# Will this change to a Trainium2 kernel pass its check?

The kernel runs 3 model parts in a row (pythia410, gru, glmedge) on the 8 cores of one Trainium2 chip. It is written with Tile and Bass and kept as a source tree under src/, which a build step joins into one file. The check builds it, runs it in the instruction-level simulator with the race detector on, and compares the outputs with a reference. The source before the change passes.

## The change

~~~diff
--- a/src/pythia410/attend.py
+++ b/src/pythia410/attend.py
@@ -13,30 +13,28 @@
             pairs.append((bank, pe.mark(pe.eng.matmul(bank.f32(n), m.qk[rows, h, ts], m.qk[rows, 2 + h, c * 512:c * 512 + n], start=True, stop=True))))
         for h, (bank, a) in enumerate(pairs):
             s, out = bank.f32(n), m.mx[:, j, h, c:c + 1]
-            dve.wait(a, m.nm_free[j], k.rest, before[h])
+            dve.wait(a, m.nm_free[j], m.nm_clear, k.rest, before[h])
             if c == 0 and not last:
                 b = dve.mark(dve.eng.tensor_reduce(out, s, axis=AX.X, op=ALU.max, negate=True))
             else:
                 first = m.mx[:, j, h, c - 1:c] if c else -FAR
                 mask = k.wide[:, 512 - n:512] if last else k.wide[:, 0:1].to_broadcast([P, n])
-                b = dve.mark(dve.eng.tensor_tensor_reduce(s, s, mask, -1.0, first, op0=ALU.add, op1=ALU.min, accum_out=m.nm[:, j, h:h + 1] if last else out))
+                b = dve.mark(dve.eng.tensor_tensor_reduce(s, s, mask, -1.0, first, op0=ALU.add, op1=ALU.min, accum_out=m.nm[:, j, 64 * (1 - h):64 * (1 - h) + 1] if last else out))
             bank.free = (b,)
             before[h] = m.nm_in[t] = b
         yield 0.03 + n * 0.0005
 def shift(L, m, k, ring, t):
     pe, dve, j, ts = L.pe, L.dve, t % 2, slice(t * P, (t + 1) * P)
     bank = ring.take(pe)
-    pe.wait(m.nm_in[t])
-    rows = [slice(64, 65), slice(0, 1)]
+    pe.wait(m.nm_in[t], m.nm_clear)
+    out = bank.bf16(BF16, P)[0:65, :]
+    m.nm_free[j] = a = pe.mark(turn(pe, out, m.nm[:, j, :], k.ident))
+    dve.wait(a, m.zeros_in)
     for h in range(2):
-        ins = turn(pe, bank.bf16(BF16, P)[rows[h], :], m.nm[:, j, h:h + 1], k.ident)
-    m.nm_free[j] = a = pe.mark(ins)
-    dve.wait(a)
-    for h in range(2):
-        ins = dve.eng.tensor_copy(m.qk[rows[h], h, ts], bank.bf16(BF16, P)[rows[h], :])
+        ins = dve.eng.tensor_copy(m.qk[0:1, 1, ts] if h else m.qk[64:65, 0, ts], out[0:1, :] if h else out[64:65, :])
     m.nm_in[t] = dve.mark(ins)
     bank.free = (m.nm_in[t],)
-    yield 0.14
+    yield 0.07
 def weights(L, m, k, ring, t):
     pe, act, ts = L.pe, L.act, slice(t * P, (t + 1) * P)
     for h in range(2):
@@ -45,7 +43,7 @@
             jn = min(4, t + 1 - j0)
             bank = ring.take(pe)
             s = bank.f32(jn, P)
-            pe.wait(m.nm_in[t], m.pick_in, k.rest)
+            pe.wait(m.nm_in[t], m.zeros_in, k.rest)
             for j in range(j0, j0 + jn):
                 ins = pe.eng.matmul(s[:, j - j0, :], m.qk[:, 2 + h, j * P:(j + 1) * P], m.qk[:, h, ts], start=True, stop=(j != t))
                 if j == t:
--- a/src/pythia410/loads.py
+++ b/src/pythia410/loads.py
@@ -1,7 +1,7 @@
 from src.common.names import P, bass
 from src.pythia410.config import CH
 def vectors(m, stream, i, part):
-    cols = ((("g_a", 0, 8), ("b_a", 8, 8)), (("g_m", 16, 8), ("b_m", 24, 8), ("b_up", 32, 4), ("b_o", 36, 1), ("b_down", 37, 1)))[part]
+    cols = ((("g_a", 0, 8), ("b_a", 8, 8)), (("g_m", 16, 8), ("b_m", 24, 8), ("b_up", 32, 4)), (("b_o", 36, 1), ("b_down", 37, 1)))[part]
     m.vec_in[part] = [stream.load(m.vecb[:, at:at + n], i[name].rearrange("(p k) -> p k", p=P)) for name, at, n in cols]
 def biases(m, stream, i):
     m.brow_in = [stream.load(m.brow[:, a, :], i[k].rearrange("(o p) -> o p", o=1)) for a, k in enumerate(("b_q", "b_k", "b_v"))]
--- a/src/pythia410/plan.py
+++ b/src/pythia410/plan.py
@@ -8,10 +8,10 @@
             ("vecb", (P, 38), BF16), ("vec", (P, 38), F32), ("cs", (P, 2, 8, NT), BF16), ("st", (P, 3, 2, 6), F32), ("mv", (P, 3, 2), F32), ("rs", (P, 3), F32),
             ("fr", (P, 2, 4, 16), F32), ("m4", (P, 2, 4, 4, 8), F32), ("qb", (P, 2, 4, 64), BF16),
             ("wdn", (P, 4, D), BF16), ("wo", (P, D), BF16), ("qk", (P, 4, T), BF16), ("va", (P, NT, 2, 65), BF16),
-            ("mx", (P, 2, 2, 4), F32), ("idle", (P, 1), F32), ("nm", (P, 2, 2), BF16), ("xs", (P, CHUNKS - 1, KT, 32), BF16, (0, 4)), ("pT", (P, 4, NT, P), BF16, (1, 5)), ("rc", (P, 2, 2), F32),
+            ("mx", (P, 2, 2, 4), F32), ("idle", (P, 1), F32), ("nm", (P, 2, 65), BF16), ("xs", (P, CHUNKS - 1, KT, 32), BF16, (0, 4)), ("pT", (P, 4, NT, P), BF16, (1, 5)), ("rc", (P, 2, 2), F32),
             ("mix", (P, 2, 2, 64), BF16), ("mixT", (P, 2, CH), BF16), ("hid", (P, 2, 4, CH), BF16),
             ("part", (P, CORES, CH), BF16, (1, 5)), ("recv", (P, CORES, CH), BF16),
-            ("xc", (P, NT, P), BF16), ("y0T", (P, CH), BF16), ("odd", (P, 4, P), BF16), ("rowsT", (P, 2, P), BF16),
+            ("xc", (P, NT, P), BF16), ("sum", (P, 4, P), F32), ("y0T", (P, CH), BF16), ("odd", (P, 4, P), BF16), ("rowsT", (P, 2, P), BF16),
             ("xg", (P, CORES, 512), BF16)]
 def place(arena, at):
     f, mid = arena.table("p", front(), at, (0, 4))
@@ -23,6 +23,6 @@
     m.xh_in, m.xh_done, m.x_in, m.xs_in, m.land_in, m.xT_in, m.xT_done, m.vec_in = {}, {}, {}, {}, {}, {0: [None] * 2}, {}, {}
     m.qb_free, m.qk_in, m.v_in, m.nm_in, m.nm_free, m.pT_in, m.pT_free = [None] * 2, {}, {}, {}, [None] * 2, {}, [None] * 4
     m.mix_free, m.mixT_in, m.mixT_free, m.hid_in, m.hid_free = [None] * 2, {}, [None] * 2, {}, [None] * 2
-    m.part_in, m.part_sent, m.mix_in, m.recv_in, m.y_read, m.rows_sent, m.xg_in = {}, [None] * 2, {}, {}, None, (), {}
+    m.part_in, m.part_sent, m.mix_in, m.recv_in, m.y_read, m.rows_sent, m.xg_in, m.sum_free = {}, [None] * 2, {}, {}, None, (), {}, None
     return m, mid, end
 
--- a/src/pythia410/prepare.py
+++ b/src/pythia410/prepare.py
@@ -3,20 +3,18 @@
 from src.common.pe import chain, turn
 from src.pythia410.config import KT, NT, T
 def zeros(L, m, k):
-    act = L.act
-    act.wait(k.rest)
+    pool = L.pool
     for i in range(4):
-        rows = slice(0, 64) if i % 2 else slice(64, P)
-        ins = act.eng.copy(m.qk[rows, i, :], k.wide[rows, 0:1].to_broadcast([64, T]))
-    m.zeros_in = act.mark(ins)
+        ins = pool.eng.memset(m.qk[0:64, i, :] if i % 2 else m.qk[64:P, i, :], 0.0)
+    pool.wait(pool.mark(ins))
+    for h in range(2):
+        ins = pool.eng.memset(m.qk[0:1, 3, :] if h else m.qk[64:65, 2, :], 1.0)
+    m.zeros_in = m.pick_in = pool.mark(ins)
 def constants(L, m, k):
+    m.nm_clear = L.pool.mark(L.pool.eng.memset(m.nm[:], 0.0))
     m.ones_in = L.pool.mark(L.pool.eng.memset(m.va[:, :, :, 64:65], 1.0))
-    L.act.wait(k.ready, m.zeros_in)
+    L.act.wait(k.ready)
     k.wide_in = L.act.mark(L.act.eng.copy(k.ident32[:], k.ident[:]))
-    for h in range(2):
-        row = slice(0, 1) if h else slice(64, 65)
-        ins = L.act.eng.copy(m.qk[row, 2 + h, :], k.ones[row, 0:1].to_broadcast([1, T]))
-    m.pick_in = L.act.mark(ins)
 def angles(L, m, k, ring):
     pe, dve = L.pe, L.dve
     bank = ring.take(pe)
@@ -45,7 +43,7 @@
 def up(L, m, ring):
     pe, dve = L.pe, L.dve
     dve.wait(*m.vec_in[1])
-    ready = dve.mark(dve.eng.tensor_copy(m.vec[:, 16:38], m.vecb[:, 16:38]))
+    ready = dve.mark(dve.eng.tensor_copy(m.vec[:, 16:36], m.vecb[:, 16:36]))
     bank = ring.take(pe)
     pe.wait(*m.vec_in[1], *m.wup_in)
     out = bank.f32(4)
@@ -54,7 +52,8 @@
     a = pe.mark(ins)
     dve.wait(a, ready)
     b = dve.mark(dve.eng.tensor_tensor(m.bup[:], out, m.vec[:, 32:36], op=ALU.add))
-    dve.eng.tensor_tensor(m.bout[:], m.vec[:, 36:37], m.vec[:, 37:38], op=ALU.add)
     bank.free = (b,)
     m.wup_ready = fold(L, [m.wup[:, j, :] for j in range(KT)], m.vec[:, 16:16 + KT], a, ready, act=2)
+    dve.wait(*m.vec_in[2])
+    dve.mark(dve.eng.tensor_tensor(m.bout[:], m.vecb[:, 36:37], m.vecb[:, 37:38], op=ALU.add))
 
--- a/src/pythia410/qkv.py
+++ b/src/pythia410/qkv.py
@@ -26,8 +26,8 @@
         for i in range(2):
             ins = turn(pe, tq[:, i, :], m.qb[:, j, 2 * i:2 * i + 2, :].rearrange("p h e -> p (h e)"), k.ident)
         m.qb_free[j] = b = pe.mark(ins)
-        act.wait(b, m.zeros_in)
-        dve.wait(b, m.zeros_in)
+        act.wait(b)
+        dve.wait(b)
         m.qk_in[t] = (act.mark(act.eng.copy(m.qk[0:64, 0:4:2, ts], tq[0:64])), dve.mark(dve.eng.tensor_copy(m.qk[64:P, 1:4:2, ts], tq[64:P])))
         bank.free = m.qk_in[t]
         yield 0.13
--- a/src/pythia410/total.py
+++ b/src/pythia410/total.py
@@ -1,25 +1,27 @@
-from src.common.names import ACT, ALU, BF16, CORES, P
-from src.common.pe import chain, turn
+from src.common.names import ALU, BF16, P
+from src.common.pe import turn
 def total(L, m, k, ring, X, Q, c, y0d):
-    pe, act, dve = L.pe, L.act, L.dve
+    pe, act, dve, pool = L.pe, L.act, L.dve, L.pool
     for j in range(2):
         t, ts = 2 * c + j, slice(j * P, (j + 1) * P)
         bank = ring.take(pe)
         s = bank.f32(P)
         pe.wait(m.xc_in)
-        pe.eng.matmul(s, m.xc[:, t, :], k.ident[:], start=True, stop=False)
-        pe.wait(m.recv_in[c][j])
-        a = pe.mark(chain(pe, s, [(k.ident[:], m.recv[:, i, ts]) for i in range(CORES)], first=False))
+        a = pe.mark(pe.eng.matmul(s, m.xc[:, t, :], k.ident[:], start=True, stop=True))
+        pool.wait(m.recv_in[c][j], m.sum_free)
+        b = pool.mark(pool.eng.tensor_tensor(m.sum[:], m.recv[:, 0:4, ts], m.recv[:, 4:8, ts], op=ALU.add))
+        for n in (2, 1):
+            pool.wait(b)
+            b = pool.mark(pool.eng.tensor_tensor(m.sum[:, 0:n], m.sum[:, 0:n], m.sum[:, n:2 * n], op=ALU.add))
+        dve.wait(a, b)
+        add = lambda out, cut: dve.mark(dve.eng.scalar_tensor_tensor(out, m.sum[:, 0, cut], m.bout[:], s[:, cut], op0=ALU.add, op1=ALU.add))
         if c < 4:
-            odd = slice(j * P // 2, (j + 1) * P // 2)
-            dve.wait(a)
-            o = dve.mark(dve.eng.tensor_scalar(m.odd[:, c, odd], s[:, 1:P:2], m.bout[:], None, op0=ALU.add))
-            m.xg_in[t], _ = X.odd.gather(m.xg[:, :, t * P // 2:(t + 1) * P // 2], m.odd[:, c, odd], "R p t -> S p R t", o)
-            act.wait(o)
-        act.wait(a, m.y_read)
-        y = act.mark(act.eng.activation(m.y0T[:, ts], s, ACT.Identity, bias=m.bout[:]))
+            o = add(m.odd[:, c, j * P // 2:(j + 1) * P // 2], slice(1, P, 2))
+            m.xg_in[t], _ = X.odd.gather(m.xg[:, :, t * P // 2:(t + 1) * P // 2], m.odd[:, c, j * P // 2:(j + 1) * P // 2], "R p t -> S p R t", o)
+        dve.wait(m.y_read)
+        y = m.sum_free = add(m.y0T[:, ts], slice(0, P))
         bank.free = (y,)
-        yield 0.6
+        yield 0.1
     bank = ring.take(pe)
     pe.wait(y)
     out = bank.bf16(BF16, 2, P)
--- a/src/schedule.py
+++ b/src/schedule.py
@@ -26,15 +26,15 @@
 def begin(w):
     L, S, Q, k, p, ring = w.L, w.S, w.Q, w.k, w.p, w.ring
     loads.own_tokens(p, S, w.pi, w.pid)
+    loads.vectors(p, S, w.pi, 1)
     loads.up_weights(p, S, w.pi)
-    loads.vectors(p, S, w.pi, 1)
+    loads.vectors(p, S, w.pi, 2)
     table(L, p, k)
     p.warmed = warm(L, ring, 3, p.xin[:, 1, 0:128], p.xin[:, 1, 0:512], *p.x_in[1])
     norm(L, p, k, 0)
     prepare.angles(L, p, k, ring)
     consts.rest(L, k)
     first(L, p, k, ring, 0)
-    prepare.zeros(L, p, k)
 def prepares(w):
     L, k, p, ring = w.L, w.k, w.p, w.ring
     prepare.qkv(L, p, k, ring)
@@ -42,6 +42,8 @@
     prepare.constants(L, p, k)
     yield 0.0
     prepare.up(L, p, ring)
+    yield 0.0
+    prepare.zeros(L, p, k)
     yield 0.0
 def others(w):
     L, k, v, g, e = w.L, w.k, w.v, w.g, w.e
@@ -142,7 +144,7 @@
     e_loads.out_weights(e, S, w.ei, p.xT_done[4])
     yield 0.0
 ORDER = (
-    ("L NPNPN FF N TP FF VV UU BB UU A O L BBBB T X",
+    ("L NPNPN FF N TPP FF VV UU BB UU A O L BBBB T X",
      "FF O BBBB UU B FF UU A XL BBBBBBBBBT",
      "VV O F BB F C BBBB UU FF BBBB C B UU A C LL BBBB G B GG BBBB",
      "X VVVV F B C B F M GGG C BBBBBBBB FF 0 T UU BBBB CO L B G BVB GG BVB 0 BVBBVBB",
@@ -151,7 +153,7 @@
      "G GG E 2 U C FF KK LL V C 1 U V 1 U V E U A B C 2 V G GG",
      "BBB EEE 2 BBB 1 V 2 KK LL 2 V EEEE G B GG 3 BBBBBB E KK L BB E BB 2 B E BB E 4 3 BB E E 3 BB 3 E 3 BB E E B 4 4 C 4 4"),
     ("CC EEE 3",),
-    ("W 4",),
+    ("4",),
 )
 def parts(w):
     chains = dict(P=prepares(w), N=norms(w.L, w.p, w.k, w.ring), F=fronts(w), V=maxima(w), U=ups(w), X=spreads(w), B=backs(w), C=close(w), T=late_sends(w), O=others(w), G=gru_steps(w), W=fillers(w), A=tables(w),
~~~

## Review

Nothing has been read yet besides the change itself. It moves the zero fill of qk to the pool engine, packs the negated maxima into a 65-column nm tile, and sums recv on the pool. This read asks how the order of chains P, V, F and W in src/schedule.py places these steps.

~~~text
$ cat -n src/schedule.py | sed -n '1,80p'
1	from src.common import consts
2	from src.common.weave import play
3	from src.glmedge import attend as e_attend
4	from src.glmedge import loads as e_loads
5	from src.glmedge import prepare as e_prepare
6	from src.glmedge import project as e_project
7	from src.glmedge.output import output
8	from src.gru import loads as g_loads
9	from src.gru import mlp as g_mlp
10	from src.gru import prepare as g_prepare
11	from src.gru import steps
12	from src.gru.config import GROUPS
13	from src.pythia410 import attend, loads, prepare
14	from src.pythia410.down import down
15	from src.pythia410.ln import first, norm, norms, send, spread, warm
16	from src.pythia410.qkv import qkv
17	from src.pythia410.total import total
18	from src.pythia410.up import table, up
19	def first_loads(w):
20	    p, S, Q = w.p, w.S, w.Q
21	    loads.angles(p, S, w.pi)
22	    loads.vectors(p, S, w.pi, 0)
23	    loads.biases(p, S, w.pi)
24	    loads.first_tokens(p, Q, w.pi)
25	    loads.qkv_weights(p, Q, w.pi)
26	def begin(w):
27	    L, S, Q, k, p, ring = w.L, w.S, w.Q, w.k, w.p, w.ring
28	    loads.own_tokens(p, S, w.pi, w.pid)
29	    loads.up_weights(p, S, w.pi)
30	    loads.vectors(p, S, w.pi, 1)
31	    table(L, p, k)
32	    p.warmed = warm(L, ring, 3, p.xin[:, 1, 0:128], p.xin[:, 1, 0:512], *p.x_in[1])
33	    norm(L, p, k, 0)
34	    prepare.angles(L, p, k, ring)
35	    consts.rest(L, k)
36	    first(L, p, k, ring, 0)
37	    prepare.zeros(L, p, k)
38	def prepares(w):
39	    L, k, p, ring = w.L, w.k, w.p, w.ring
40	    prepare.qkv(L, p, k, ring)
41	    yield 0.0
42	    prepare.constants(L, p, k)
43	    yield 0.0
44	    prepare.up(L, p, ring)
45	    yield 0.0
46	def others(w):
47	    L, k, v, g, e = w.L, w.k, w.v, w.g, w.e
48	    g_loads.vectors(v, w.S, w.gi, w.pid)
49	    e_loads.vectors(v, w.S, w.ei)
50	    yield 0.0
51	    e_prepare.tables(L, e)
52	    e_loads.angles(e, w.S, w.ei)
53	    yield 0.0
54	    v.turn(L, w.ring.take(L.pe), k.ident, k.ready)
55	    yield from g_prepare.state(L, g, v, k, w.ring)
56	    yield from e_prepare.rotation(L, e, k)
57	def fronts(w):
58	    for c in range(5):
59	        yield from qkv(w.L, w.p, w.k, w.ring, c)
60	def maxima(w):
61	    for t in range(10):
62	        yield from attend.peaks(w.L, w.p, w.k, w.ring, t)
63	def spreads(w):
64	    for c in range(1, 5):
65	        yield from spread(w.L, w.p, c)
66	def ups(w):
67	    for c in range(5):
68	        yield from up(w.L, w.p, w.k, w.ring, c)
69	def tables(w):
70	    while True:
71	        table(w.L, w.p, w.k)
72	        yield 0.0
73	def fillers(w):
74	    while True:
75	        warm(w.L, w.ring, 2, w.k.ident[:], w.k.wide[:], w.k.rest)
76	        yield 0.5
77	def backs(w):
78	    L, p, k, ring = w.L, w.p, w.k, w.ring
79	    for c in range(5):
80	        front = [(f, t) for f in (attend.shift, attend.weights) for t in (2 * c, 2 * c + 1)]
~~~

The chains are set out: zeros moves from begin to a fourth part of prepares, behind prepare.up. This read asks how play consumes the ORDER strings and where the W chain and the removed filler matter.

~~~text
$ cat -n src/schedule.py | sed -n '77,156p'
77	def backs(w):
78	    L, p, k, ring = w.L, w.p, w.k, w.ring
79	    for c in range(5):
80	        front = [(f, t) for f in (attend.shift, attend.weights) for t in (2 * c, 2 * c + 1)]
81	        for f, t in sorted(front, key=lambda x: x[1]) if c == 4 else front:
82	            yield from f(L, p, k, ring, t)
83	        for t in (2 * c, 2 * c + 1):
84	            yield from attend.mix(L, p, k, ring, t)
85	        yield from attend.turn_mix(L, p, k, ring, c)
86	        yield from down(L, p, ring, w.X, c)
87	def late_sends(w):
88	    for c in range(1, 5):
89	        send(w.p, w.X, c, w.p.land_in.get(c - 1), *(w.p.recv_in[0] if c == 4 else ()))
90	        yield 0.0
91	def close(w):
92	    for c in range(5):
93	        yield from total(w.L, w.p, w.k, w.ring, w.X, w.Q, c, w.y0d)
94	def gru_steps(w):
95	    for s in range(8):
96	        yield from steps.drive(w.L, w.g, w.p.xg, w.p.xg_in, s)
97	        yield from steps.step(w.L, w.g, w.v, w.X, s)
98	def gru_rows(w, n):
99	    L, g, k, ring = w.L, w.g, w.k, w.ring
100	    yield from g_mlp.project(L, g, w.v, ring, w.X, w.p.odd, n)
101	    yield from g_mlp.center(L, g, k, ring, n)
102	    yield from g_mlp.widen(L, g, k, ring, w.X, n)
103	    yield from g_mlp.narrow(L, g, k, ring, w.X, w.Q, w.y1d[n], n)
104	    if n == 0:
105	        yield from g_mlp.first(L, g, k, ring, w.X, w.e.yg[:])
106	def glm_keys(w):
107	    for q in range(6):
108	        yield from e_prepare.keys(w.L, w.e, w.k, w.ring, q)
109	def glm(w):
110	    L, e, k, ring = w.L, w.e, w.k, w.ring
111	    yield from e_project.rms(L, e, w.v, k, ring, w.pid, w.g.yg_in)
112	    yield from e_project.project(L, e, ring)
113	    yield from e_project.rotate(L, e, k, ring)
114	    yield from e_attend.scores(L, e, k, ring)
115	    yield from e_attend.soft(L, e, k, ring)
116	    yield from e_attend.mix(L, e, ring, w.X)
117	    yield from output(L, e, k, ring, w.X, w.Q, w.pid, w.y2d)
118	def later_loads(w):
119	    S, p, g, e = w.S, w.p, w.g, w.e
120	    S.longest = 512
121	    loads.down_weights(p, S, w.pi)
122	    yield 0.0
123	    S.ahead = 8
124	    S.lane.wait(p.land_in[1])
125	    loads.columns(p, S, w.pi, w.pid)
126	    g_loads.recurrent(g, S, w.gi, w.pid)
127	    yield 0.0
128	    S.ahead = 4
129	    g_loads.mlp(g, S, w.gi)
130	    yield 0.0
131	    for q in range(6):
132	        e_loads.keys(e, S, w.ei, q)
133	        yield 0.0
134	        if q == 1:
135	            e_loads.kv_weights(e, S, w.ei)
136	            e_loads.values(e, S, w.ei)
137	            yield 0.0
138	            e_loads.q_weights(e, S, w.ei, 0, *p.xT_in[4], p.xT_done[3])
139	            yield 0.0
140	            e_loads.q_weights(e, S, w.ei, 1)
141	            yield 0.0
142	    e_loads.out_weights(e, S, w.ei, p.xT_done[4])
143	    yield 0.0
144	ORDER = (
145	    ("L NPNPN FF N TP FF VV UU BB UU A O L BBBB T X",
146	     "FF O BBBB UU B FF UU A XL BBBBBBBBBT",
147	     "VV O F BB F C BBBB UU FF BBBB C B UU A C LL BBBB G B GG BBBB",
148	     "X VVVV F B C B F M GGG C BBBBBBBB FF 0 T UU BBBB CO L B G BVB GG BVB 0 BVBBVBB",
149	     "00 BB U 0 G U C GG A X LL BBBB 1 C BBBB 0 0 BBBB C"),
150	    ("B GGG 1 BBBB 1 BBBBB FF",
151	     "G GG E 2 U C FF KK LL V C 1 U V 1 U V E U A B C 2 V G GG",
152	     "BBB EEE 2 BBB 1 V 2 KK LL 2 V EEEE G B GG 3 BBBBBB E KK L BB E BB 2 B E BB E 4 3 BB E E 3 BB 3 E 3 BB E E B 4 4 C 4 4"),
153	    ("CC EEE 3",),
154	    ("W 4",),
155	)
156	def parts(w):
~~~

This read asks how peaks, shift, weights and the readers of qk, nm and mx wait for their tiles in src/pythia410/attend.py.

~~~text
$ cat -n src/pythia410/attend.py | sed -n '1,80p'
1	from src.common.names import ACT, ALU, AX, BF16, FAR, P
2	from src.common.pe import turn
3	from src.pythia410.config import SCALE
4	def peaks(L, m, k, ring, t):
5	    pe, dve, j, ts = L.pe, L.dve, t % 2, slice(t * P, (t + 1) * P)
6	    nk = (t + 1) * P
7	    n_c, before = -(-nk // 512), [None] * 2
8	    for c in range(n_c):
9	        n, last, pairs = min(512, nk - c * 512), c == n_c - 1, []
10	        for h in range(2):
11	            bank, rows = ring.take(pe), slice(64 * h, 64 * h + 64)
12	            pe.wait(*m.qk_in[t])
13	            pairs.append((bank, pe.mark(pe.eng.matmul(bank.f32(n), m.qk[rows, h, ts], m.qk[rows, 2 + h, c * 512:c * 512 + n], start=True, stop=True))))
14	        for h, (bank, a) in enumerate(pairs):
15	            s, out = bank.f32(n), m.mx[:, j, h, c:c + 1]
16	            dve.wait(a, m.nm_free[j], k.rest, before[h])
17	            if c == 0 and not last:
18	                b = dve.mark(dve.eng.tensor_reduce(out, s, axis=AX.X, op=ALU.max, negate=True))
19	            else:
20	                first = m.mx[:, j, h, c - 1:c] if c else -FAR
21	                mask = k.wide[:, 512 - n:512] if last else k.wide[:, 0:1].to_broadcast([P, n])
22	                b = dve.mark(dve.eng.tensor_tensor_reduce(s, s, mask, -1.0, first, op0=ALU.add, op1=ALU.min, accum_out=m.nm[:, j, h:h + 1] if last else out))
23	            bank.free = (b,)
24	            before[h] = m.nm_in[t] = b
25	        yield 0.03 + n * 0.0005
26	def shift(L, m, k, ring, t):
27	    pe, dve, j, ts = L.pe, L.dve, t % 2, slice(t * P, (t + 1) * P)
28	    bank = ring.take(pe)
29	    pe.wait(m.nm_in[t])
30	    rows = [slice(64, 65), slice(0, 1)]
31	    for h in range(2):
32	        ins = turn(pe, bank.bf16(BF16, P)[rows[h], :], m.nm[:, j, h:h + 1], k.ident)
33	    m.nm_free[j] = a = pe.mark(ins)
34	    dve.wait(a)
35	    for h in range(2):
36	        ins = dve.eng.tensor_copy(m.qk[rows[h], h, ts], bank.bf16(BF16, P)[rows[h], :])
37	    m.nm_in[t] = dve.mark(ins)
38	    bank.free = (m.nm_in[t],)
39	    yield 0.14
40	def weights(L, m, k, ring, t):
41	    pe, act, ts = L.pe, L.act, slice(t * P, (t + 1) * P)
42	    for h in range(2):
43	        slot = 2 * (t % 2) + h
44	        for j0 in range(0, t + 1, 4):
45	            jn = min(4, t + 1 - j0)
46	            bank = ring.take(pe)
47	            s = bank.f32(jn, P)
48	            pe.wait(m.nm_in[t], m.pick_in, k.rest)
49	            for j in range(j0, j0 + jn):
50	                ins = pe.eng.matmul(s[:, j - j0, :], m.qk[:, 2 + h, j * P:(j + 1) * P], m.qk[:, h, ts], start=True, stop=(j != t))
51	                if j == t:
52	                    ins = pe.eng.matmul(s[:, j - j0, :], k.ident[:], k.mask[:], start=False, stop=True)
53	            a = pe.mark(ins)
54	            act.wait(a, m.pT_free[slot], *m.xh_done.values())
55	            m.pT_in[slot] = act.mark(act.eng.activation(m.pT[:, slot, j0:j0 + jn, :], s, ACT.Exp, scale=SCALE))
56	            bank.free = (m.pT_in[slot],)
57	            yield 0.06 * jn
58	def mix(L, m, k, ring, t):
59	    pe, dve, r = L.pe, L.dve, t % 2
60	    bank = ring.take(pe)
61	    o = bank.f32(2, 65)
62	    for h in range(2):
63	        slot = 2 * r + h
64	        pe.wait(m.pT_in[slot], m.v_in[t], m.ones_in)
65	        for j in range(t + 1):
66	            ins = pe.eng.matmul(o[:, h, :], m.pT[:, slot, j, :], m.va[:, j, h, :], start=(j == 0), stop=(j == t))
67	        m.pT_free[slot] = a = pe.mark(ins)
68	        if h == 0:
69	            yield 0.055 * (t + 1)
70	    dve.wait(a)
71	    b = dve.mark(dve.eng.reciprocal(m.rc[:, r, :], o[:, :, 64]))
72	    dve.wait(b, m.mix_free[r])
73	    b = dve.mark(dve.eng.tensor_tensor(m.mix[:, r], o[:, :, 0:64], m.rc[:, r, :].unsqueeze(2).to_broadcast([P, 2, 64]), op=ALU.mult))
74	    bank.free = (b,)
75	    m.mix_in[t] = b
76	    yield 0.055 * (t + 1)
77	def turn_mix(L, m, k, ring, c):
78	    pe, dve = L.pe, L.dve
79	    bank = ring.take(pe)
80	    out = bank.bf16(BF16, 2, P)
~~~

The order strings place the two last parts of P before the first B, and peaks reads only rows 64h to 64h+63 of qk, apart from the zero rows. Open hazards: a pool queue block in total, reuse of recv, sum and nm bytes, bout and vec readers, nm_clear, zeros_in. Who uses these names, and what runs on the pool?

~~~text
$ grep -rnE 'pool|gpsimd|zeros_in|pick_in|\.bout|vec_in|recv_in|recv\[|y_read' src
src/main.py:69:                    getattr(w.X, n).settle(w.L.pool)
src/main.py:70:                w.L.pool.wait(*w.hello)
src/schedule.py:89:        send(w.p, w.X, c, w.p.land_in.get(c - 1), *(w.p.recv_in[0] if c == 4 else ()))
src/common/sections.py:16:    work = [lanes.pe, lanes.act, lanes.dve, lanes.pool]
src/common/sections.py:27:            done.setdefault((lanes.pool.sem, 1), []).append(ap)
src/common/names.py:8:ENGINES = {mybir.EngineType.PE: "pe", mybir.EngineType.Activation: "act", mybir.EngineType.DVE: "dve", mybir.EngineType.Pool: "pool", mybir.EngineType.SP: "sp"}
src/common/lanes.py:29:        for k, eng in (("pe", nc.tensor), ("act", nc.scalar), ("dve", nc.vector), ("pool", nc.gpsimd), ("sp", nc.sync)):
src/common/consts.py:5:    pool = L.pool
src/common/consts.py:6:    g = pool.eng
src/common/consts.py:7:    pool.wait(pool.mark(g.memset(k.ident[:], 0.0)))
src/common/consts.py:10:    k.ready = pool.mark(g.memset(k.ones[:], 1.0))
src/common/consts.py:12:    pool = L.pool
src/common/consts.py:13:    g = pool.eng
src/common/consts.py:14:    a = pool.mark(g.memset(k.mask[:], 0.0)), pool.mark(g.memset(k.wide[:], 0.0))
src/common/consts.py:16:    pool.wait(*a)
src/common/consts.py:19:    k.rest = pool.mark(ins)
src/common/exchange.py:3:        self.pool, self.depth, self.k = lanes.pool, depth, 0
src/common/exchange.py:11:        g, (turn, i) = self.pool.eng, divmod(self.k, self.depth)
src/common/exchange.py:13:        self.pool.wait(*after)
src/common/exchange.py:15:        self.pool.flag()
src/common/exchange.py:18:        inc = self.pool.eng.remote_dma_broadcast_local_sem_inc
src/common/exchange.py:24:    ins = lanes.pool.eng.remote_sem_update_broadcast(heard, told)
src/common/norms.py:4:    pool, n, lane = L.pool, v.shape[0], lane or L.dve
src/common/norms.py:9:    pool.wait(k.ready, lane.mark(ins))
src/common/norms.py:10:    return pool.mark(pool.eng.tensor_tensor(col, col, k.power[0:n, :], op=ALU.pow))
src/common/point.py:7:        self.pool, self.sp, self.section, self.open = lanes.pool, lanes.sp, 0, 0
src/common/point.py:11:        g, sent = self.pool.eng, self.sent[source]
src/common/point.py:14:        self.pool.wait(*after)
src/pythia410/down.py:5:    m.recv_in[c] = [None] * 2
src/pythia410/down.py:22:                m.recv_in[c][j], m.part_sent[j] = X.part.swap(m.recv[:, :, ts], m.part[:, :, ts], "R p S t -> S p R t", m.part_in[c], m.xg_in.get(2 * c - 2 + j))
src/pythia410/total.py:11:        pe.wait(m.recv_in[c][j])
src/pythia410/total.py:12:        a = pe.mark(chain(pe, s, [(k.ident[:], m.recv[:, i, ts]) for i in range(CORES)], first=False))
src/pythia410/total.py:16:            o = dve.mark(dve.eng.tensor_scalar(m.odd[:, c, odd], s[:, 1:P:2], m.bout[:], None, op0=ALU.add))
src/pythia410/total.py:19:        act.wait(a, m.y_read)
src/pythia410/total.py:20:        y = act.mark(act.eng.activation(m.y0T[:, ts], s, ACT.Identity, bias=m.bout[:]))
src/pythia410/total.py:28:    m.y_read = b = pe.mark(ins)
src/pythia410/rope.py:2:def rope(pool, m, t, j, ready):
src/pythia410/rope.py:3:    g = pool.eng
src/pythia410/rope.py:6:    pool.wait(ready, m.cs_in)
src/pythia410/rope.py:9:    x = pool.mark(ins)
(68 lines in all)
~~~

The same question continues in the file that total changes: how do the lines after the loop read y0T, set y_read and end the block, and which queue carries the store?

~~~text
$ cat -n src/pythia410/total.py | sed -n '1,50p'
1	from src.common.names import ACT, ALU, BF16, CORES, P
2	from src.common.pe import chain, turn
3	def total(L, m, k, ring, X, Q, c, y0d):
4	    pe, act, dve = L.pe, L.act, L.dve
5	    for j in range(2):
6	        t, ts = 2 * c + j, slice(j * P, (j + 1) * P)
7	        bank = ring.take(pe)
8	        s = bank.f32(P)
9	        pe.wait(m.xc_in)
10	        pe.eng.matmul(s, m.xc[:, t, :], k.ident[:], start=True, stop=False)
11	        pe.wait(m.recv_in[c][j])
12	        a = pe.mark(chain(pe, s, [(k.ident[:], m.recv[:, i, ts]) for i in range(CORES)], first=False))
13	        if c < 4:
14	            odd = slice(j * P // 2, (j + 1) * P // 2)
15	            dve.wait(a)
16	            o = dve.mark(dve.eng.tensor_scalar(m.odd[:, c, odd], s[:, 1:P:2], m.bout[:], None, op0=ALU.add))
17	            m.xg_in[t], _ = X.odd.gather(m.xg[:, :, t * P // 2:(t + 1) * P // 2], m.odd[:, c, odd], "R p t -> S p R t", o)
18	            act.wait(o)
19	        act.wait(a, m.y_read)
20	        y = act.mark(act.eng.activation(m.y0T[:, ts], s, ACT.Identity, bias=m.bout[:]))
21	        bank.free = (y,)
22	        yield 0.6
23	    bank = ring.take(pe)
24	    pe.wait(y)
25	    out = bank.bf16(BF16, 2, P)
26	    for j in range(2):
27	        ins = turn(pe, out[:, j, :], m.y0T[:, j * P:(j + 1) * P], k.ident)
28	    m.y_read = b = pe.mark(ins)
29	    act.wait(b, *m.rows_sent)
30	    r = act.mark(act.eng.copy(m.rowsT[:], out))
31	    bank.free = (r,)
32	    dst = y0d[c].rearrange("(j p) (r c) -> p j r c", p=P, c=P)
33	    m.rows_sent = Q.store(dst[:, :, 0, :], m.rowsT[:], r), X.first.send("y0", lambda rank: dst[:, :, rank, :], m.rowsT[:], r)
34	    yield 0.13
~~~

Line 22 of src/pythia410/down.py orders a recv overwrite after xg_in[2c-2+j], and the new odd add waits the last pool sum, so that reuse looks kept. The grep cut off before loads, plan and prepare. How does the exchange wait, clear and count its semaphores on the pool?

~~~text
$ cat -n src/common/exchange.py | sed -n '1,60p'
1	class Channel:
2	    def __init__(self, tc, lanes, name, depth=2):
3	        self.pool, self.depth, self.k = lanes.pool, depth, 0
4	        self.arrive = [tc.alloc_semaphore(f"{name}_arrive{i}") for i in range(depth)]
5	        self.sent = [tc.alloc_semaphore(f"{name}_sent{i}") for i in range(depth)]
6	    def gather(self, dst, src, pattern, *after):
7	        return self._send(dst, src, dict(repeat=pattern), after)
8	    def swap(self, dst, src, pattern, *after):
9	        return self._send(dst, src, dict(rearrange=pattern), after)
10	    def _send(self, dst, src, how, after):
11	        g, (turn, i) = self.pool.eng, divmod(self.k, self.depth)
12	        self.k += 1
13	        self.pool.wait(*after)
14	        g.remote_dma_broadcast_einops(dst, src, remote_sem=self.arrive[i], local_sem=self.sent[i], **how)
15	        self.pool.flag()
16	        return (self.arrive[i], 16 * (turn + 1)), (self.sent[i], g.remote_dma_broadcast_local_sem_inc * (turn + 1))
17	    def settle(self, lane):
18	        inc = self.pool.eng.remote_dma_broadcast_local_sem_inc
19	        for i in range(min(self.k, self.depth)):
20	            turns = (self.k - i - 1) // self.depth + 1
21	            lane.wait((self.sent[i], inc * turns), (self.arrive[i], 16 * turns))
22	def hello(tc, lanes):
23	    heard, told = tc.alloc_semaphore("hello"), tc.alloc_semaphore("hello_told")
24	    ins = lanes.pool.eng.remote_sem_update_broadcast(heard, told)
25	    return (heard, ins.ins.remote_sem_inc()), (told, ins.ins.local_sem_inc())
~~~

This read asks how an engine's marks, waits and flags are counted in src/common/lanes.py, and whether a lane's wait skips None or its own marks.

~~~text
$ cat -n src/common/lanes.py | sed -n '1,60p'
1	class Lane:
2	    def __init__(self, tc, eng, name, lanes):
3	        self.eng, self.sem, self.n, self.base, self.seen, self.last = eng, tc.alloc_semaphore(f"lane_{name}"), 0, 0, {}, -1
4	        self.marks, self.lanes, self.name = [], lanes, name
5	        lanes[self.sem.num] = self
6	    def mark(self, ins):
7	        at = int(ins.ins.name.split("-")[1])
8	        if at <= self.last:
9	            raise ValueError(f"{ins.ins.name} is marked behind I-{self.last}")
10	        self.last = at
11	        ins.then_inc(self.sem, 1)
12	        self.n += 1
13	        self.marks.append(at)
14	        return self.sem, self.n
15	    def flag(self):
16	        if self.n > self.base:
17	            self.wait((self.sem, self.n))
18	        return self.mark(self.eng.nop())
19	    def wait(self, *marks):
20	        for sem, n in filter(None, marks):
21	            if self.seen.get(sem.num, 0) < n:
22	                base = self.lanes[sem.num].base if sem.num in self.lanes else 0
23	                if n > base:
24	                    self.eng.wait_ge(sem, n - base)
25	                self.seen[sem.num] = n
26	class Lanes:
27	    def __init__(self, tc):
28	        nc, lanes = tc.nc, {}
29	        for k, eng in (("pe", nc.tensor), ("act", nc.scalar), ("dve", nc.vector), ("pool", nc.gpsimd), ("sp", nc.sync)):
30	            setattr(self, k, Lane(tc, eng, k, lanes))
~~~

This read asks where sum, nm and the tiles around them lie in src/pythia410/plan.py, and what shares their bytes.

~~~text
$ cat -n src/pythia410/plan.py | sed -n '1,30p'
1	from types import SimpleNamespace
2	from src.common.names import BF16, CORES, F32, P
3	from src.pythia410.config import CH, CHUNKS, D, KT, NT, T
4	def front():
5	    return [("land", (P, 3, CORES, KT, 32), BF16, (0, 3)), ("xT1", (P, KT, CH), BF16, (0, 3)), ("xT0", (P, KT, CH), BF16), ("wqkv", (P, 3, KT, P), BF16), ("wup", (P, KT, 512), BF16)]
6	def back():
7	    return [("bqkv", (P, 6, 64), F32), ("brow", (1, 3, P), BF16), ("bup", (P, 4), F32), ("bout", (P, 1), F32),
8	            ("vecb", (P, 38), BF16), ("vec", (P, 38), F32), ("cs", (P, 2, 8, NT), BF16), ("st", (P, 3, 2, 6), F32), ("mv", (P, 3, 2), F32), ("rs", (P, 3), F32),
9	            ("fr", (P, 2, 4, 16), F32), ("m4", (P, 2, 4, 4, 8), F32), ("qb", (P, 2, 4, 64), BF16),
10	            ("wdn", (P, 4, D), BF16), ("wo", (P, D), BF16), ("qk", (P, 4, T), BF16), ("va", (P, NT, 2, 65), BF16),
11	            ("mx", (P, 2, 2, 4), F32), ("idle", (P, 1), F32), ("nm", (P, 2, 2), BF16), ("xs", (P, CHUNKS - 1, KT, 32), BF16, (0, 4)), ("pT", (P, 4, NT, P), BF16, (1, 5)), ("rc", (P, 2, 2), F32),
12	            ("mix", (P, 2, 2, 64), BF16), ("mixT", (P, 2, CH), BF16), ("hid", (P, 2, 4, CH), BF16),
13	            ("part", (P, CORES, CH), BF16, (1, 5)), ("recv", (P, CORES, CH), BF16),
14	            ("xc", (P, NT, P), BF16), ("y0T", (P, CH), BF16), ("odd", (P, 4, P), BF16), ("rowsT", (P, 2, P), BF16),
15	            ("xg", (P, CORES, 512), BF16)]
16	def place(arena, at):
17	    f, mid = arena.table("p", front(), at, (0, 4))
18	    b, end = arena.table("p", back(), mid, (0, 5))
19	    b["csr"] = arena.place("p_csr", (NT, 2, 1024), BF16, at=arena.at("p_part"), life=(0, 0))
20	    b["xin"] = arena.place("p_xin", (P, 3, D), BF16, at=arena.at("p_pT"), life=(0, 0))
21	    m = SimpleNamespace(**f, **b)
22	    m.xT = [m.xT0, m.xT1]
23	    m.xh_in, m.xh_done, m.x_in, m.xs_in, m.land_in, m.xT_in, m.xT_done, m.vec_in = {}, {}, {}, {}, {}, {0: [None] * 2}, {}, {}
24	    m.qb_free, m.qk_in, m.v_in, m.nm_in, m.nm_free, m.pT_in, m.pT_free = [None] * 2, {}, {}, {}, [None] * 2, {}, [None] * 4
25	    m.mix_free, m.mixT_in, m.mixT_free, m.hid_in, m.hid_free = [None] * 2, {}, [None] * 2, {}, [None] * 2
26	    m.part_in, m.part_sent, m.mix_in, m.recv_in, m.y_read, m.rows_sent, m.xg_in = {}, [None] * 2, {}, {}, None, (), {}
27	    return m, mid, end
~~~

This read asks which wait orders bout and the folded weights behind up in src/pythia410/prepare.py, and who reads vec columns 36 and 37.

~~~text
$ cat -n src/pythia410/prepare.py | sed -n '1,62p'
1	from src.common.fold import fold
2	from src.common.names import ALU, BF16, P
3	from src.common.pe import chain, turn
4	from src.pythia410.config import KT, NT, T
5	def zeros(L, m, k):
6	    act = L.act
7	    act.wait(k.rest)
8	    for i in range(4):
9	        rows = slice(0, 64) if i % 2 else slice(64, P)
10	        ins = act.eng.copy(m.qk[rows, i, :], k.wide[rows, 0:1].to_broadcast([64, T]))
11	    m.zeros_in = act.mark(ins)
12	def constants(L, m, k):
13	    m.ones_in = L.pool.mark(L.pool.eng.memset(m.va[:, :, :, 64:65], 1.0))
14	    L.act.wait(k.ready, m.zeros_in)
15	    k.wide_in = L.act.mark(L.act.eng.copy(k.ident32[:], k.ident[:]))
16	    for h in range(2):
17	        row = slice(0, 1) if h else slice(64, 65)
18	        ins = L.act.eng.copy(m.qk[row, 2 + h, :], k.ones[row, 0:1].to_broadcast([1, T]))
19	    m.pick_in = L.act.mark(ins)
20	def angles(L, m, k, ring):
21	    pe, dve = L.pe, L.dve
22	    bank = ring.take(pe)
23	    pe.wait(k.ready, *m.csr_in)
24	    out = bank.bf16(BF16, 16, NT)
25	    for a in range(2):
26	        for n in range(8):
27	            ins = turn(pe, out[:, 8 * a + n, :], m.csr[:, a, n:1024:8], k.ident)
28	    a = pe.mark(ins)
29	    dve.wait(a)
30	    m.cs_in = dve.mark(dve.eng.tensor_copy(m.cs[:].rearrange("p a n t -> p (a n) t"), out))
31	    bank.free = (m.cs_in,)
32	def qkv(L, m, k, ring):
33	    pe, dve = L.pe, L.dve
34	    dve.wait(*m.vec_in[0])
35	    ready = dve.mark(dve.eng.tensor_copy(m.vec[:, 0:16], m.vecb[:, 0:16]))
36	    bank = ring.take(pe)
37	    pe.wait(k.ready, *m.vec_in[0], *m.wqkv_in, *m.brow_in)
38	    out = bank.f32(3, P)
39	    used = [pe.mark(chain(pe, out, [(m.vecb[:, 8 + j:9 + j].to_broadcast([P, P]), m.wqkv[:, :, j, :])], first=(j == 0), last=False)) for j in range(KT)]
40	    a = pe.mark(chain(pe, out, [(k.ones[0:1, :], m.brow[:])], first=False))
41	    m.wqkv_ready = fold(L, [m.wqkv[:, :, j, :] for j in range(KT)], m.vec[:, 0:KT], ready, used=used)
42	    dve.wait(a)
43	    m.bqkv_in = dve.mark(dve.eng.tensor_copy(m.bqkv[:].rearrange("p a e -> p (a e)"), bank.f32(384)))
44	    bank.free = (m.bqkv_in,)
45	def up(L, m, ring):
46	    pe, dve = L.pe, L.dve
47	    dve.wait(*m.vec_in[1])
48	    ready = dve.mark(dve.eng.tensor_copy(m.vec[:, 16:38], m.vecb[:, 16:38]))
49	    bank = ring.take(pe)
50	    pe.wait(*m.vec_in[1], *m.wup_in)
51	    out = bank.f32(4)
52	    for h in range(4):
53	        ins = chain(pe, out[:, h:h + 1], [(m.wup[:, j, h:512:4], m.vecb[:, 24 + j:25 + j]) for j in range(KT)])
54	    a = pe.mark(ins)
55	    dve.wait(a, ready)
56	    b = dve.mark(dve.eng.tensor_tensor(m.bup[:], out, m.vec[:, 32:36], op=ALU.add))
57	    dve.eng.tensor_tensor(m.bout[:], m.vec[:, 36:37], m.vec[:, 37:38], op=ALU.add)
58	    bank.free = (b,)
59	    m.wup_ready = fold(L, [m.wup[:, j, :] for j in range(KT)], m.vec[:, 16:16 + KT], a, ready, act=2)
~~~

Exchange shows the channel counts rise per turn and each send waits its after marks on the pool; qk, nm and sum have the life (0, 5), and sum adds 4*128*4 = 2048 bytes ahead of y0T. Open: capacity, shared bytes, the load stream's semaphores and the play order. Where are place, table, load and play, and what limit is checked?

~~~text
$ grep -rnE 'class (Arena|Stream)|def (table|place|at|load|play)\b|raise|arena|ahead|play\(|place\(|stop_at|limit|W=|SBUF' src
src/main.py:5:from src.common.arena import SIZE, Arena
src/main.py:33:    with nc.sbuf_tensor("arena", [P, SIZE // 2], BF16), ExitStack() as stack:
src/main.py:37:        w.p, _, at = p_plan.place(A, at)
src/main.py:38:        w.g, at = g_plan.place(A, at)
src/main.py:39:        w.e, at = e_plan.place(A, at)
src/main.py:40:        print("arena end", at, "of", SIZE)
src/gru/plan.py:4:def table():
src/gru/plan.py:12:def place(arena, at):
src/gru/plan.py:13:    t, end = arena.table("g", table(), at)
src/schedule.py:123:    S.ahead = 8
src/schedule.py:128:    S.ahead = 4
src/schedule.py:157:    chains = dict(P=prepares(w), N=norms(w.L, w.p, w.k, w.ring), F=fronts(w), V=maxima(w), U=ups(w), X=spreads(w), B=backs(w), C=close(w), T=late_sends(w), O=others(w), G=gru_steps(w), W=fillers(w), A=tables(w),
src/schedule.py:163:        play(chains, *lines)
src/common/arena.py:4:class Arena:
src/common/arena.py:7:    def place(self, name, shape, dtype, at, life):
src/common/arena.py:10:            raise ValueError(f"{name}: bytes {at} to {at + size} of {SIZE}")
src/common/arena.py:13:                raise ValueError(f"{name} and {other} share bytes in one phase")
src/common/arena.py:16:    def at(self, name):
src/common/arena.py:18:    def table(self, prefix, rows, at, life=(0, 9)):
src/common/arena.py:21:            out[name] = self.place(f"{prefix}_{name}", shape, dtype, at, own[0] if own else life)
src/common/stream.py:1:class Stream:
src/common/stream.py:3:        self.lane, self.open, self.longest, self.ahead, self.marks = lane, [], 4096, depth, []
src/common/stream.py:5:    def load(self, dst, src, *after, longest=0):
src/common/stream.py:7:        self.lane.wait(*after, *(self.marks[k - n] for n in {depth, self.ahead} if k >= n))
src/common/lanes.py:9:            raise ValueError(f"{ins.ins.name} is marked behind I-{self.last}")
src/common/weave.py:1:def play(chains, *lines):
src/common/weave.py:2:    for letter in "".join(lines).replace(" ", ""):
src/common/weave.py:4:            raise ValueError(f"no piece of {letter} is left")
src/common/consts.py:2:def table():
src/common/vectors.py:4:def table():
src/common/vectors.py:9:    def load(self, stream, name, src):
src/pythia410/plan.py:16:def place(arena, at):
src/pythia410/plan.py:17:    f, mid = arena.table("p", front(), at, (0, 4))
src/pythia410/plan.py:18:    b, end = arena.table("p", back(), mid, (0, 5))
src/pythia410/plan.py:19:    b["csr"] = arena.place("p_csr", (NT, 2, 1024), BF16, at=arena.at("p_part"), life=(0, 0))
src/pythia410/plan.py:20:    b["xin"] = arena.place("p_xin", (P, 3, D), BF16, at=arena.at("p_pT"), life=(0, 0))
src/pythia410/up.py:4:def table(L, m, k):
src/build.py:3:The modules import each other as usual, by full path: "from src.common.arena import place", "from src.common import arena".
src/build.py:20:    return SRC.parent / (module.replace(".", "/") + ".py")
src/build.py:47:        self.prefix = "" if name == "src.main" else name.removeprefix("src.").replace(".", "_") + "__"
(53 lines in all)
~~~

This read asks how a load marks its semaphore in src/common/stream.py, since the change splits vectors into three parts and reorders them against the up weights.

~~~text
$ cat -n src/common/stream.py | sed -n '1,40p'
1	class Stream:
2	    def __init__(self, tc, lane, name, depth):
3	        self.lane, self.open, self.longest, self.ahead, self.marks = lane, [], 4096, depth, []
4	        self.sems = [tc.alloc_semaphore(f"{name}{i}") for i in range(depth)]
5	    def load(self, dst, src, *after, longest=0):
6	        k, depth = len(self.marks), len(self.sems)
7	        self.lane.wait(*after, *(self.marks[k - n] for n in {depth, self.ahead} if k >= n))
8	        self.lane.eng.dma_start(out=dst, in_=src, max_dma_last_dim=longest or self.longest).then_inc(self.sems[k % depth], 16)
9	        self.marks.append((self.sems[k % depth], 16 * (k // depth + 1)))
10	        return self.marks[-1]
11	    def pieces(self, dst, src, dim, count, *after, longest=0):
12	        n = dst.shape[dim] // count
13	        cut = lambda ap, i: ap[(slice(None),) * dim + (slice(i * n, (i + 1) * n),)]
14	        return [self.load(cut(dst, i), cut(src, i), *after, longest=longest) for i in range(count)]
15	    def store(self, dst, src, *after):
16	        self.open.append(self.load(dst, src, *after))
17	        return self.open[-1]
18	    def settle(self, lane):
19	        lane.wait(*self.open)
20	        self.open = []
~~~

No printed line gives the arena end; stream loads keep per-slot counts and wait for the mark one depth earlier, so the split vectors cannot mix counts. Open: SBUF capacity. What is SIZE, and which tiles follow pythia410's end in the other plans, with which lives?

~~~text
$ grep -rnE '\("[a-zA-Z0-9]+", \([A-Z0-9]+, .*(F32|BF16)|SIZE|arena\.(at|place|table)|at \+|(self|k|k_)\.used|^ +return .*size' src
src/main.py:5:from src.common.arena import SIZE, Arena
src/main.py:33:    with nc.sbuf_tensor("arena", [P, SIZE // 2], BF16), ExitStack() as stack:
src/main.py:40:        print("arena end", at, "of", SIZE)
src/gru/plan.py:6:    return [("win", (P, KT, 3, P), BF16), ("wbk", (P, KT, 3, P), BF16), ("wo", (P, KT, P), BF16), ("wup", (P, KT, 2 * P), BF16),
src/gru/plan.py:7:            ("wdn", (P, 2 * KT, P), BF16), ("bh", (P, 2), F32), ("h0", (B, 9, P), BF16), ("hT", (P, STEPS + 1, KT, B), BF16),
src/gru/plan.py:8:            ("th", (P, 2 * B), F32), ("mine", (P, 2, B), BF16), *gates, ("bup", (P, 2), F32),
src/gru/plan.py:9:            ("x1h", (P, STEPS * B), BF16), ("x1l", (P, STEPS * B), BF16), ("xa", (P, 2, KT, MOST), BF16), ("cc", (P, 2, KT, MOST), BF16),
src/gru/plan.py:10:            ("sq", (P, 2, KT, MOST), BF16), ("x1", (P, MOST), F32), ("rs", (P, 1), F32), ("hid", (P, 2 * MOST), BF16), ("hg", (P, 2, CORES, 2 * MOST), BF16),
src/gru/plan.py:11:            ("yT", (P, 48), BF16), ("rows", (P, P), BF16)]
src/gru/plan.py:13:    t, end = arena.table("g", table(), at)
src/common/arena.py:3:SIZE = 212800
src/common/arena.py:9:        if at % 32 or at + size > SIZE:
src/common/arena.py:10:            raise ValueError(f"{name}: bytes {at} to {at + size} of {SIZE}")
src/common/arena.py:12:            if at < hi and lo < at + size and first <= life[1] and life[0] <= last:
src/common/arena.py:14:        self.regions.append((name, at, at + size, life))
src/common/arena.py:22:            at += -(-prod(shape[1:]) * BYTES[dtype] // 32) * 32
src/common/consts.py:3:    return [("ident", (P, P), BF16), ("ones", (P, P), BF16), ("avg", (P, P), BF16), ("mask", (P, P), BF16), ("wide", (P, 512), BF16), ("power", (P, 1), F32), ("ident32", (P, P), F32)]
src/common/vectors.py:5:    return [("rows", (P, P), BF16), ("col", (P, ROWS), F32), ("colb", (P, ROWS), BF16)]
src/common/norms.py:16:        ins = chain(pe, out, [(t[:, at:at + rows], k.avg[:, 0:1]) for t in tiles])
src/common/norms.py:22:        ins = pe.eng.matmul(bank.f32(n)[:, at:at + rows], col[0:rows, j:j + 1].to_broadcast([rows, P]), k.ident32[0:rows, 0:rows], start=True, stop=True)
src/pythia410/plan.py:5:    return [("land", (P, 3, CORES, KT, 32), BF16, (0, 3)), ("xT1", (P, KT, CH), BF16, (0, 3)), ("xT0", (P, KT, CH), BF16), ("wqkv", (P, 3, KT, P), BF16), ("wup", (P, KT, 512), BF16)]
src/pythia410/plan.py:7:    return [("bqkv", (P, 6, 64), F32), ("brow", (1, 3, P), BF16), ("bup", (P, 4), F32), ("bout", (P, 1), F32),
src/pythia410/plan.py:8:            ("vecb", (P, 38), BF16), ("vec", (P, 38), F32), ("cs", (P, 2, 8, NT), BF16), ("st", (P, 3, 2, 6), F32), ("mv", (P, 3, 2), F32), ("rs", (P, 3), F32),
src/pythia410/plan.py:9:            ("fr", (P, 2, 4, 16), F32), ("m4", (P, 2, 4, 4, 8), F32), ("qb", (P, 2, 4, 64), BF16),
src/pythia410/plan.py:10:            ("wdn", (P, 4, D), BF16), ("wo", (P, D), BF16), ("qk", (P, 4, T), BF16), ("va", (P, NT, 2, 65), BF16),
src/pythia410/plan.py:11:            ("mx", (P, 2, 2, 4), F32), ("idle", (P, 1), F32), ("nm", (P, 2, 2), BF16), ("xs", (P, CHUNKS - 1, KT, 32), BF16, (0, 4)), ("pT", (P, 4, NT, P), BF16, (1, 5)), ("rc", (P, 2, 2), F32),
src/pythia410/plan.py:12:            ("mix", (P, 2, 2, 64), BF16), ("mixT", (P, 2, CH), BF16), ("hid", (P, 2, 4, CH), BF16),
src/pythia410/plan.py:13:            ("part", (P, CORES, CH), BF16, (1, 5)), ("recv", (P, CORES, CH), BF16),
src/pythia410/plan.py:14:            ("xc", (P, NT, P), BF16), ("y0T", (P, CH), BF16), ("odd", (P, 4, P), BF16), ("rowsT", (P, 2, P), BF16),
src/pythia410/plan.py:15:            ("xg", (P, CORES, 512), BF16)]
src/pythia410/plan.py:17:    f, mid = arena.table("p", front(), at, (0, 4))
src/pythia410/plan.py:18:    b, end = arena.table("p", back(), mid, (0, 5))
src/pythia410/plan.py:19:    b["csr"] = arena.place("p_csr", (NT, 2, 1024), BF16, at=arena.at("p_part"), life=(0, 0))
src/pythia410/plan.py:20:    b["xin"] = arena.place("p_xin", (P, 3, D), BF16, at=arena.at("p_pT"), life=(0, 0))
src/pythia410/loads.py:5:    m.vec_in[part] = [stream.load(m.vecb[:, at:at + n], i[name].rearrange("(p k) -> p k", p=P)) for name, at, n in cols]
src/glmedge/plan.py:6:    return [("wkv", (P, KT, 256), BF16), ("kT", (P, B, 2, P), BF16), ("vc", (P, B, 2, P), BF16), ("kc", (P, 2, 4, 2, P), BF16, (0, 3)), ("csb", (P, 2), BF16),
src/glmedge/plan.py:7:            ("csf", (P, 2), F32), ("swap", (P, 64, 2), BF16), ("rt", (P, P), BF16), ("sel", (BG, B), BF16), ("one", (P, 1), F32),
src/glmedge/plan.py:8:            ("yg", (P, CORES, 48), BF16), ("y", (P, CORES, B), BF16), ("sqy", (P, CORES, B), BF16), ("h", (P, KT, B), BF16),
src/glmedge/plan.py:9:            ("rs", (P, 2), F32), ("root", (P, B), F32), ("qkv", (P, 6, B), BF16), ("qT", (P, B, G), BF16), ("kn", (P, B), BF16), ("vn", (B, P), BF16),
src/glmedge/plan.py:10:            ("pr", (P, B, G), F32), ("mx", (BG, 2), F32), ("den", (BG, 2), F32),
(49 lines in all)
~~~

The last grep gave SIZE = 212800 and 32-byte rounding, so alignment holds; the arena end was not shown, since not all shapes in the other plans have printed sizes, and capacity stays open. Each other hazard was worked through on read lines or is named open in the trace. Does the changed kernel pass the check?

## Verdict

1. The qk fill moves from act to pool, after the first fronts. Fronts write rows 0-63 of indices 0, 2 and rows 64-127 of 1, 3; the memsets take the complements. peaks reads head rows 64h to 64h+63 of indices h and 2+h, so no filler row. shift and weights wait zeros_in; the four P letters match four pieces, before the first B.
2. nm becomes 65 columns: head 0 in column 64, head 1 in column 0, so one turn gives rows 64 and 0, as before. peaks and shift wait nm_clear; peaks waits nm_free.
3. total sums recv on pool. The odd add waits the last sum, and its gather gives xg_in, which down.py line 22 makes the next swap await. sum_free orders the reuse of m.sum; y_read orders y0T.
4. Pool now blocks on recv_in. The swap that feeds it stands earlier in the same program on each core, so likely no cycle.
5. Vector part 2 has its own marks; stream.py line 7 waits one depth back, so slot counts do not mix. bout is written and, in total, read on dve.
6. Capacity: sum adds 2048 bytes, nm goes from 32 to 288 rounded bytes, 2304 in all, against SIZE 212800. The old end was not seen. This is open and weighs most. Also open: act users of constants that leaned on the dropped act wait for k.rest, and any lines of fold. Likely harmless.

Forecast: passes.

## The check

~~~text
tile_stack_pythia410_gru_glmedge.py: 40 modules, 1408 lines
Relative error of output 0 in the simulator: 3.566e-03
Relative error of output 1 in the simulator: 4.822e-03
Relative error of output 2 in the simulator: 5.893e-03
1 passed
~~~

## What the pass rests on

The changed kernel passed with relative errors of 3.566e-03, 4.822e-03 and 5.893e-03. One new cross-engine step is the handover of m.sum from pool to dve in src/pythia410/total.py. Does the kernel fail when dve waits only for the PE mark a, and no longer for the pool mark b?

In total, pool adds the eight recv blocks into m.sum in three dependent steps, and dve then reads m.sum[:, 0] together with the PE result in s. The mark b of the last pool add is what hands m.sum to dve. The PE matmul behind mark a no longer reads recv, so a says nothing about the arrivals or the pool sums. Without b, dve can read m.sum while pool still waits or adds: the bytes are then unwritten, half summed, or from the previous tile, and the race detector or the uninitialized check should object.

~~~diff
--- a/src/pythia410/total.py
+++ b/src/pythia410/total.py
@@ -13,7 +13,7 @@
         for n in (2, 1):
             pool.wait(b)
             b = pool.mark(pool.eng.tensor_tensor(m.sum[:, 0:n], m.sum[:, 0:n], m.sum[:, n:2 * n], op=ALU.add))
-        dve.wait(a, b)
+        dve.wait(a)
         add = lambda out, cut: dve.mark(dve.eng.scalar_tensor_tensor(out, m.sum[:, 0, cut], m.bout[:], s[:, cut], op0=ALU.add, op1=ALU.add))
         if c < 4:
             o = add(m.odd[:, c, j * P // 2:(j + 1) * P // 2], slice(1, P, 2))
~~~

The check fails in the run, likely with a RaceCondition between the pool add that writes m.sum and the dve add that reads it; if dve comes before any pool add, an uninitialized read of m.sum is reported instead.

~~~text
tile_stack_pythia410_gru_glmedge.py: 40 modules, 1408 lines
E   concourse.bass_interp.WorkerFailure: Worker process crashed during simulation: 2 (exit code 1), 3 (exit code 1), 5 (exit code 1), 6 (exit code 1), 8 (exit code 1)
E   Worker 2 raised RuntimeError: Attempt to read data for sbuf tensor timed_kernel/p_sum_138 (id: 51) accessed memory that's uninitialized [len(self.mem_ids) = 121]
E   caused by RuntimeError: in instruction I-1082: OpDebugInfo(OpDebugInfoData { op_name: None, tensorizer_id: None, filename: Some("tile_stack_pythia410_gru_glmedge.py"), lineno: Some(486), bass_funcname: Some("pythia410_total__total.<locals>.<lambda>"), kernel_name: Some("test_tile_stack_pythia410_gru_glmedge:timed_kernel"), 
E   (The other workers' errors are in this exception's `raised`, and on stderr.)
1 failed
~~~

## Why

In src/pythia410/total.py of the changed kernel, pool adds the recv blocks into m.sum in three steps, and dve waits for both the PE mark a and the last pool mark b before it reads s and m.sum. That kernel passed. With b alone taken out of that wait, the check failed: worker 2 reported an uninitialized read of p_sum in the lambda of total. This bears out the handover from pool to dve; the runs do not isolate sum_free, nm_clear, zeros_in or the pool's wait for recv_in.

In the source before the change and in the version that passed, the dve add into odd stood behind a wait for the mark of the engine that finished the recv sum, PE in the first and pool in the second; without the pool mark the new version failed.

Read before the verdict: src/schedule.py:1-80, src/schedule.py:77-156, src/pythia410/attend.py:1-80, src/pythia410/total.py:1-50, src/common/exchange.py:1-60, src/common/lanes.py:1-60, src/pythia410/plan.py:1-30, src/pythia410/prepare.py:1-62, src/common/stream.py:1-40.
